# Will this change to a Trainium2 kernel pass its check?

The kernel runs 3 model parts in a row (ast, sdxl, stablelm) on the 8 cores of one Trainium2 chip. It is written with Tile and Bass and kept as a source tree under src/, which a build step joins into one file. The check builds it, runs it in the instruction-level simulator with the race detector on, and compares the outputs with a reference. The source before the change passes.

## The change

~~~diff
--- a/src/common/selfattention.py
+++ b/src/common/selfattention.py
@@ -33,7 +33,6 @@
     for name, tile in zip(("full", "shared"), mixed):
         arrival = back.send(name, tile)
     env.stream.hold_for(arrival)
-    keep_warm(env, 6)
     mixT, n = env.mem.tile("mixT", [P, kt, TOK], BF16), split.full_tiles
     bias_v = (bias_v()[:, :n], bias_v()[:, n:]) if bias_v else (None, None)
     attend.turn_full(env, back.landed["full"], mixT[:, :n], bias_v[0])
--- a/src/stablelm/attention.py
+++ b/src/stablelm/attention.py
@@ -116,14 +116,18 @@
         self.did("turned", i, last, self.s.pe, self.back, mix)
         self.need(nc.scalar, "turned", i)
         self.did("own", i, nc.scalar.copy(self.own[i][:], back), self.s.act, self.back, self.own[i])
-    def run(self):
+    def section(self, first, last):
         with Section(self.env, "lm_attend", ("pe", "act", "dve")) as self.s:
             pipeline([
                 (self.score, 0), (self.flip, 2), (lambda u: self.empty(u, True), 2), (self.top, 0), (self.weigh, 0),
-                (lambda u: self.empty(u, False), 2), (self.mix_in, 3), (self.turn, 4)], UNITS)
-def run(env, qT, kT, v, tables, out):
+                (lambda u: self.empty(u, False), 2), (self.mix_in, 3), (self.turn, 4)], UNITS, range(first, last))
+    def run(self, between):
+        self.section(0, 2)
+        between()
+        self.section(2, UNITS + 4)
+def run(env, qT, kT, v, tables, out, between):
     units, mixed = Units(env, qT, kT, v, tables), []
-    units.run()
+    units.run(between)
     for i, (n0, n1) in enumerate(TILES):
         part = env.net.region(("r0a", "r0b", "r1a")[i], CORES * PAIRS * (n1 - n0)).rearrange("p (r f) -> p r f", r=CORES)
         env.net.gather(part, units.own[i][:].rearrange("p m t -> p (m t)"), "R p f -> S p R f")
--- a/src/stablelm/layer.py
+++ b/src/stablelm/layer.py
@@ -34,7 +34,8 @@
         for which in range(3):
             self.folded.biases(which, self.cols.tile[:])
         keep_warm(env, 12)
-        outs = qkv.Projections(env, self.folded.tile, halves, self.folded.bias, t).run()
+        projections = qkv.Projections(env, self.folded.tile, halves, self.folded.bias, t)
+        outs = projections.run()
         store_y1()
-        attention.run(env, *outs, t, Output(env, self.w_o, slices, t).tile)
+        attention.run(env, *outs, t, Output(env, self.w_o, slices, t).tile, projections.finish)
 
--- a/src/stablelm/qkv.py
+++ b/src/stablelm/qkv.py
@@ -64,6 +64,11 @@
         with Section(self.env, "lm_qkv", ("pe", "act", "dve")) as self.s:
             for u in range(UNITS):
                 self.product(u, 0)
-            pipeline([(lambda u: self.product(u, 1), 0), (self.take, 0), (self.multiply, 0), (self.rotate, 2)], UNITS)
+            rotate = lambda u: u < 2 * PAIRS and self.rotate(u)
+            pipeline([(lambda u: self.product(u, 1), 0), (self.take, 0), (self.multiply, 0), (rotate, 2)], UNITS)
         return self.outs
+    def finish(self):
+        with Section(self.env, "lm_values", ("pe", "dve")) as self.s:
+            for u in range(2 * PAIRS, UNITS):
+                self.rotate(u)
 
~~~

## Review

The diff splits Projections.run into run and finish, and moves the last rotate steps, from unit 2 * PAIRS on, between two attention sections. Which tiles, PSUM banks and semaphores do product, take, multiply and rotate use in src/stablelm/qkv.py, the file of the hunk?

~~~text
$ cat -n src/stablelm/qkv.py | sed -n '1,72p'
1	from src.common.env import ACT, ALU, BF16, F32, P
2	from src.common.order import pipeline
3	from src.common.section import Section
4	from src.stablelm.config import KT, OWN, PAIRS, SLOTS, TILES, WIDE
5	UNITS = 3 * PAIRS
6	class Projections:
7	    def __init__(self, env, w, halves, bias, tables):
8	        mem, self.env, self.w, self.halves, self.bias, self.tables = env.mem, env, w, halves, bias, tables
9	        self.outs = [mem.tile("qT_rot", [P, PAIRS, WIDE], BF16), mem.tile("kT_rot", [P, PAIRS, WIDE], BF16), mem.tile("values", [P, len(TILES), PAIRS, P], BF16)]
10	        self.acc = [mem.bank_at([P, 512], F32, n) for n in range(UNITS)]
11	        self.turned = [mem.bank_at([P, 512], F32, n) for n in (6, 7)]
12	        self.plain = [mem.tile("plain", [P, WIDE], BF16) for _ in range(3)]
13	        self.by_cos, self.by_sin = ([mem.tile(name, [P, WIDE], BF16) for _ in range(3)] for name in ("by_cos", "by_sin"))
14	        self.marks = {}
15	    def did(self, name, u, instruction, steps, *tiles):
16	        self.marks[name, u] = steps.mark(instruction)
17	        steps.touch(*tiles)
18	    def need(self, engine, name, u):
19	        if (name, u) in self.marks:
20	            self.s.need(engine, self.marks[name, u])
21	    def product(self, u, half):
22	        which, m = divmod(u, PAIRS)
23	        out = self.acc[u][:, :WIDE].rearrange("p (r t) -> p r t", r=SLOTS)
24	        for k in range(KT // 2):
25	            at = half * (KT // 2) + k
26	            last = self.env.nc.tensor.matmul(out, lhsT=self.w[:, which, at, m * P : (m + 1) * P], rhs=self.halves[half][:, :SLOTS, k, :], start=at == 0, stop=at == KT - 1)
27	        if half:
28	            self.did("product", u, last, self.s.pe, self.acc[u], self.w, *(self.env.net.tiles[r] for r in ("r2a", "r2b")))
29	    def take(self, u):
30	        nc, plain = self.env.nc, self.plain[u % 3]
31	        self.need(nc.scalar, "product", u)
32	        self.need(nc.scalar, "multiplied", u - 3)
33	        self.did("taken", u, nc.scalar.activation(plain[:], self.acc[u][:, :WIDE], ACT.Identity, scale=0.125 if u < PAIRS else 1.0, bias=self.bias[:, u : u + 1]), self.s.act, self.acc[u], plain, self.bias)
34	    def multiply(self, u):
35	        if u >= 2 * PAIRS:
36	            return
37	        nc, plain, cos, sin = self.env.nc, self.plain[u % 3], self.by_cos[u % 3], self.by_sin[u % 3]
38	        self.need(nc.vector, "taken", u)
39	        self.need(nc.vector, "rotated", u - 3)
40	        nc.vector.tensor_tensor(cos[:], plain[:], self.tables.cos[:], op=ALU.mult)
41	        self.did("multiplied", u, nc.vector.tensor_tensor(sin[:], plain[:], self.tables.sin[:], op=ALU.mult), self.s.dve, plain, cos, sin, self.tables.cos, self.tables.sin)
42	    def rotate(self, u):
43	        nc, bank, (which, m) = self.env.nc, self.turned[u % 2], divmod(u, PAIRS)
44	        self.need(nc.tensor, "out", u - 2)
45	        if which < 2:
46	            cos, sin = self.by_cos[u % 3], self.by_sin[u % 3]
47	            self.need(nc.tensor, "multiplied", u)
48	            nc.tensor.matmul(bank[:, :WIDE], lhsT=self.env.ident[:], rhs=cos[:], start=True, stop=False)
49	            last = nc.tensor.matmul(bank[:, :WIDE], lhsT=self.tables.swap[:], rhs=sin[:], start=False, stop=True)
50	            self.did("rotated", u, last, self.s.pe, bank, cos, sin, self.env.ident, self.tables.swap)
51	            self.need(nc.scalar, "rotated", u)
52	            self.did("out", u, nc.scalar.copy(self.outs[which][:, m, :], bank[:, :WIDE]), self.s.act, bank, self.outs[which])
53	            return
54	        turned, plain = bank[:].bitcast(BF16)[:, : len(TILES) * P].rearrange("p (i c) -> p i c", c=P), self.plain[u % 3]
55	        self.need(nc.tensor, "taken", u)
56	        for i, (n0, n1) in enumerate(TILES):
57	            last = nc.tensor.transpose(turned[: n1 - n0, i, :], plain[:, n0:n1], self.env.ident[:])
58	        self.did("rotated", u, last, self.s.pe, bank, plain)
59	        self.need(nc.vector, "rotated", u)
60	        last_tile, n = len(TILES) - 1, TILES[-1][1] - TILES[-1][0]
61	        nc.vector.tensor_copy(self.outs[2][:, :last_tile, m, :], turned[:, :last_tile])
62	        self.did("out", u, nc.vector.tensor_copy(self.outs[2][:n, last_tile, m, :], turned[:n, last_tile]), self.s.dve, bank, self.outs[2])
63	    def run(self):
64	        with Section(self.env, "lm_qkv", ("pe", "act", "dve")) as self.s:
65	            for u in range(UNITS):
66	                self.product(u, 0)
67	            pipeline([(lambda u: self.product(u, 1), 0), (self.take, 0), (self.multiply, 0), (self.rotate, 2)], UNITS)
68	        return self.outs
~~~

The lines show banks 6 and 7 as turned, three plain tiles, and marks stored in self.marks across sections, so finish asks need for "taken" marks of lm_qkv from inside lm_values (qkv.py 16, 20, 55); whether need then waits is not shown here. The attention hunk now surrounds that work. Which banks and tiles does src/stablelm/attention.py take?

~~~text
$ cat -n src/stablelm/attention.py | sed -n '1,80p'
1	from src.common.env import ACT, ALU, AXIS, BF16, CORES, F32, HEAD, P
2	from src.common.order import pipeline
3	from src.common.section import Section
4	from src.common.warm import keep_warm
5	from src.stablelm.config import HEADS, PAIRS, TILES
6	UNITS = PAIRS * len(TILES)
7	LAST = len(TILES) - 1
8	KEYS = TILES[LAST][1]
9	FLIPPED = len(TILES) * P
10	FILLERS = 4
11	class Units:
12	    def __init__(self, env, qT, kT, v, tables):
13	        mem, self.env, self.qT, self.kT, self.v, self.tables = env.mem, env, qT, kT, v, tables
14	        self.scores = [mem.bank_at([P, 2, 512], F32, n) for n in (0, 2)]
15	        self.flips = [mem.bank_at([P, 512], F32, n) for n in (4, 5)]
16	        self.acc, self.back = mem.bank_at([P, HEADS, HEAD], F32, 6), mem.bank_at([P, 512], F32, 7)
17	        tiles = lambda n, name, shape, dtype: [mem.tile(name, shape, dtype) for _ in range(n)]
18	        self.p, self.pT, self.tops = tiles(3, "p1", [P, 2, KEYS], BF16), tiles(2, "pT1", [P, 2 * len(TILES), P], BF16), tiles(3, "top", [P, 2], F32)
19	        self.sums, self.invs = tiles(len(TILES), "sums", [P, HEADS], F32), tiles(len(TILES), "inv", [P, HEADS], F32)
20	        self.mixes, self.own = tiles(2, "mix4", [P, HEADS, HEAD], BF16), [mem.tile("mixT_own", [P, PAIRS, n1 - n0], BF16) for n0, n1 in TILES]
21	        self.marks = {}
22	    def did(self, name, u, instruction, steps, *tiles):
23	        self.marks[name, u] = steps.mark(instruction)
24	        steps.touch(*tiles)
25	    def need(self, engine, name, u):
26	        if (name, u) in self.marks:
27	            self.s.need(engine, self.marks[name, u])
28	    def score(self, u):
29	        nc, s, (i, m) = self.env.nc, self.scores[u % 2], divmod(u, PAIRS)
30	        n0, n1 = TILES[i]
31	        n = n1 - n0
32	        self.need(nc.tensor, "weighed", u - 2)
33	        for a in range(2):
34	            rows = slice(HEAD * a, HEAD * a + HEAD)
35	            out, bank = (rows, 0) if i == LAST else (slice(0, n), a)
36	            nc.tensor.matmul(s[out, bank, :n1], lhsT=self.qT[rows, m, n0:n1], rhs=self.kT[rows, m, :n1], start=True, stop=False)
37	            last = nc.tensor.matmul(s[out, bank, n0:n1], lhsT=self.env.ident[:, :n], rhs=self.tables.mask[:, :n], start=False, stop=True)
38	        self.did("scored", u, last, self.s.pe, self.qT, self.kT, self.env.ident, self.tables.mask)
39	        if u == 1:
40	            for _ in range(4):
41	                nc.tensor.matmul(self.back[:], lhsT=self.env.ident[:], rhs=self.env.fuel[:], start=True, stop=True)
42	    def top(self, u):
43	        nc, s, top, (i, _) = self.env.nc, self.scores[u % 2], self.tops[u % 3], divmod(u, PAIRS)
44	        n1, heads = TILES[i][1], slice(0, 1 if i == LAST else 2)
45	        self.need(nc.vector, "scored", u)
46	        self.did("topped", u, nc.vector.tensor_reduce(out=top[:, heads], in_=s[:, heads, :n1], axis=AXIS.X, op=ALU.max, negate=True), self.s.dve)
47	    def weigh(self, u):
48	        nc, s, p, top, (i, m) = self.env.nc, self.scores[u % 2], self.p[u % 3], self.tops[u % 3], divmod(u, PAIRS)
49	        n1 = TILES[i][1]
50	        self.need(nc.scalar, "topped", u)
51	        for a in range(1 if i == LAST else 2):
52	            at = m if i == LAST else PAIRS * m + a
53	            last = nc.scalar.activation(p[:, a, :n1], s[:, a, :n1], ACT.Exp, bias=top[:, a : a + 1], accum_out=self.sums[i][:, at : at + 1])
54	        self.did("weighed", u, last, self.s.act, s, p, top, self.sums[i])
55	    def turned(self, u):
56	        return self.flips[u % 2][:].bitcast(BF16)[:, : 2 * len(TILES) * P].rearrange("p (i t) -> p i t", t=P)
57	    def flip(self, u):
58	        nc, p, (i, _) = self.env.nc, self.p[u % 3], divmod(u, PAIRS)
59	        self.need(nc.tensor, "emptied", u - 2)
60	        for _ in range(FILLERS):
61	            nc.tensor.matmul(self.flips[u % 2][:, FLIPPED:], lhsT=self.env.ident[:], rhs=self.env.fuel[:, FLIPPED:], start=True, stop=True)
62	        self.need(nc.tensor, "weighed", u)
63	        for a in range(1 if i == LAST else 2):
64	            for j, (k0, k1) in enumerate(TILES[: i + 1]):
65	                last = nc.tensor.transpose(self.turned(u)[: k1 - k0, a * (i + 1) + j, :], p[:, a, k0:k1], self.env.ident[:])
66	        self.did("flipped", u, last, self.s.pe, self.flips[u % 2], p, self.env.fuel)
67	    def empty(self, u, act):
68	        i = u // PAIRS
69	        if (i == 1) != act:
70	            return
71	        nc, pT = self.env.nc, self.pT[u % 2]
72	        steps, engine = (self.s.act, nc.scalar) if act else (self.s.dve, nc.vector)
73	        self.need(engine, "flipped", u)
74	        self.need(engine, "mixed", u - 2)
75	        n = 2 * (i + 1) if i < LAST else LAST
76	        last = self.env.copy(pT[:, :n], self.turned(u)[:, :n], "act" if act else "dve")
77	        if i == LAST:
78	            last = self.env.copy(pT[:HEAD, n], self.turned(u)[:HEAD, n], "dve")
79	        self.did("emptied", u, last, steps, self.flips[u % 2], pT)
80	    def mix_in(self, u):
~~~

The lines show score of unit 1 writing back, bank 7, with four filler matmuls (attention.py 39-41), acc taking bank 6 (16), and no touch of s or back by score (38). The hunk's section split lies further down. Which steps read values, acc and back, and with which marks across the split?

~~~text
$ cat -n src/stablelm/attention.py | sed -n '80,140p'
80	    def mix_in(self, u):
81	        nc, pT, (i, m) = self.env.nc, self.pT[u % 2], divmod(u, PAIRS)
82	        n = TILES[i][1] - TILES[i][0]
83	        if m == 0:
84	            self.need(nc.tensor, "left", i - 1)
85	        self.need(nc.tensor, "emptied", u)
86	        for a in range(2):
87	            for j, (k0, k1) in enumerate(TILES[: i + 1]):
88	                at, queries = (j, slice(HEAD * a, HEAD * a + HEAD)) if i == LAST else (a * (i + 1) + j, slice(0, n))
89	                last = nc.tensor.matmul(self.acc[:n, PAIRS * m + a, :], lhsT=pT[: k1 - k0, at, queries], rhs=self.v[: k1 - k0, j, m, HEAD * a : HEAD * a + HEAD], start=j == 0, stop=j == i)
90	        self.did("mixed", u, last, self.s.pe, self.acc, pT, self.v)
91	        if m == PAIRS - 1:
92	            self.leave(i, n, u)
93	    def leave(self, i, n, u):
94	        nc, sums, inv, mix = self.env.nc, self.sums[i], self.invs[i], self.mixes[i % 2]
95	        self.need(nc.vector, "weighed", u)
96	        if i == LAST:
97	            for a in range(2):
98	                last = nc.vector.reciprocal(inv[:HEAD, a::2], sums[HEAD * a : HEAD * (a + 1), :PAIRS])
99	        else:
100	            last = nc.vector.reciprocal(inv[:n], sums[:n])
101	        self.did("inverse", i, last, self.s.dve, sums, inv)
102	        self.need(nc.vector, "inverse", i)
103	        self.need(nc.vector, "mixed", u)
104	        self.need(nc.vector, "turned", i - 2)
105	        self.did("left", i, nc.vector.tensor_tensor(mix[:n], self.acc[:n], inv[:n].unsqueeze(2).to_broadcast([n, HEADS, HEAD]), op=ALU.mult), self.s.dve, self.acc, inv, mix)
106	    def turn(self, u):
107	        if u % PAIRS != PAIRS - 1:
108	            return
109	        nc, i = self.env.nc, u // PAIRS
110	        n, mix = TILES[i][1] - TILES[i][0], self.mixes[i % 2]
111	        back = self.back[:].bitcast(BF16)[:, : PAIRS * n].rearrange("p (m t) -> p m t", t=n)
112	        self.need(nc.tensor, "left", i)
113	        self.need(nc.tensor, "own", i - 1)
114	        for m in range(PAIRS):
115	            last = nc.tensor.transpose(back[:, m, :], mix[:n].rearrange("q h e -> q (h e)")[:, m::PAIRS], self.env.ident[:n, :n])
116	        self.did("turned", i, last, self.s.pe, self.back, mix)
117	        self.need(nc.scalar, "turned", i)
118	        self.did("own", i, nc.scalar.copy(self.own[i][:], back), self.s.act, self.back, self.own[i])
119	    def run(self):
120	        with Section(self.env, "lm_attend", ("pe", "act", "dve")) as self.s:
121	            pipeline([
122	                (self.score, 0), (self.flip, 2), (lambda u: self.empty(u, True), 2), (self.top, 0), (self.weigh, 0),
123	                (lambda u: self.empty(u, False), 2), (self.mix_in, 3), (self.turn, 4)], UNITS)
124	def run(env, qT, kT, v, tables, out):
125	    units, mixed = Units(env, qT, kT, v, tables), []
126	    units.run()
127	    for i, (n0, n1) in enumerate(TILES):
128	        part = env.net.region(("r0a", "r0b", "r1a")[i], CORES * PAIRS * (n1 - n0)).rearrange("p (r f) -> p r f", r=CORES)
129	        env.net.gather(part, units.own[i][:].rearrange("p m t -> p (m t)"), "R p f -> S p R f")
130	        mixed.append(part.rearrange("p r (m t) -> p r m t", t=n1 - n0))
131	    for i in range(len(TILES)):
132	        keep_warm(env, 3)
133	        out(i, mixed[i])
~~~

The hunks rest on bank_at, mem.tile, Section and pipeline, each called in the printed lines of qkv.py and attention.py. Whether a later bank_at or tile frees an earlier tile is not yet shown. In which files and lines are these helpers defined, and where are the slots of plain, p1, pT1 and the attention tiles named?

~~~text
$ grep -rnE 'def (bank_at|tile|pipeline|touch|mark|need|hold_for|keep_warm)\b|class (Section|Arena|Mem)|"(plain|p1|pT1|top|mix4|mixT_own|values|by_cos|sums|inv)"' src
src/sdxl/plan.py:13:        ("kT", 2 * CORES * TOK, 2, "sdxl.qkv", "sdxl.attend"), ("values", 12 * SPLIT.width, 1, "sdxl.qkv", "sdxl.attend"), ("p", 2 * CORES * TOK, 4, "sdxl.attend", "sdxl.attend"),
src/sdxl/memory.py:5:class Memory:
src/common/warm.py:2:def keep_warm(env, n, ring="one"):
src/common/section.py:8:    def mark(self, instruction):
src/common/section.py:12:    def touch(self, *tiles):
src/common/section.py:16:class Section:
src/common/section.py:22:    def need(self, engine, mark):
src/common/arena.py:34:class Arena:
src/common/arena.py:42:    def tile(self, name, shape, dtype):
src/common/arena.py:51:    def bank_at(self, shape, dtype, place):
src/common/stream.py:82:    def hold_for(self, marker):
src/common/order.py:7:def pipeline(steps, count, ticks=None):
src/common/selfattention.py:29:        with Section(env, "values", ("pe", "act", "dve") if split.full == 2 else ("pe", "dve")) as s:
src/common/plan.py:7:    "top": (32, 6), "sums": (32, 4), "inv": (32, 4),
src/common/vectors.py:47:    def tile(self):
src/common/ownheads.py:11:        self.values = mem.tile("values", [P, TILES, split.width], BF16)
src/common/crossattend.py:14:        n, top = size(g), mem.tile("top", [TOK, 8], F32)
src/common/crossattend.py:26:        inv, sums = mem.tile("inv", [TOK, 8], F32), acc[:, GROUP * HEAD : GROUP * HEAD + n]
src/common/attend.py:16:        self.tops = [mem.tile("top", [P, 1], F32) for _ in range(4)]
src/common/attend.py:17:        self.sums, self.invs = ([mem.tile(name, [P, TILES], F32) for _ in range(self.groups)] for name in ("sums", "inv"))
src/common/attend.py:21:    def need(self, engine, name, u):
src/ast/plan.py:18:            ("kT", 2 * CORES * TOK, 1, s + "qkv", s + "attend"), ("values", 12 * SPLIT.width, 1, s + "qkv", s + "attend"), ("p", 2 * CORES * TOK, 4, s + "attend", s + "attend"),
src/stablelm/plan.py:13:        ("plain", 2 * WIDE, 3, "lm.qkv", "lm.qkv"), ("by_cos", 2 * WIDE, 3, "lm.qkv", "lm.qkv"), ("by_sin", 2 * WIDE, 3, "lm.qkv", "lm.qkv"),
src/stablelm/plan.py:15:        ("values", 2 * len(TILES) * MINE, 1, "lm.qkv", "lm.attend"),
src/stablelm/plan.py:16:        ("p1", 4 * 320, 3, "lm.attend", "lm.attend"), ("pT1", 4 * len(TILES) * P, 2, "lm.attend", "lm.attend"), ("mix4", 2 * MINE, 2, "lm.attend", "lm.attend"),
src/stablelm/plan.py:17:        ("mixT_own", 2 * PAIRS * P, 3, "lm.attend", "lm.attend"), ("y2_own", 2 * MINE, 3, "lm.attend", "lm.attend"),
src/stablelm/attention.py:18:        self.p, self.pT, self.tops = tiles(3, "p1", [P, 2, KEYS], BF16), tiles(2, "pT1", [P, 2 * len(TILES), P], BF16), tiles(3, "top", [P, 2], F32)
src/stablelm/attention.py:19:        self.sums, self.invs = tiles(len(TILES), "sums", [P, HEADS], F32), tiles(len(TILES), "inv", [P, HEADS], F32)
src/stablelm/attention.py:20:        self.mixes, self.own = tiles(2, "mix4", [P, HEADS, HEAD], BF16), [mem.tile("mixT_own", [P, PAIRS, n1 - n0], BF16) for n0, n1 in TILES]
src/stablelm/attention.py:25:    def need(self, engine, name, u):
src/stablelm/qkv.py:9:        self.outs = [mem.tile("qT_rot", [P, PAIRS, WIDE], BF16), mem.tile("kT_rot", [P, PAIRS, WIDE], BF16), mem.tile("values", [P, len(TILES), PAIRS, P], BF16)]
src/stablelm/qkv.py:12:        self.plain = [mem.tile("plain", [P, WIDE], BF16) for _ in range(3)]
src/stablelm/qkv.py:13:        self.by_cos, self.by_sin = ([mem.tile(name, [P, WIDE], BF16) for _ in range(3)] for name in ("by_cos", "by_sin"))
src/stablelm/qkv.py:18:    def need(self, engine, name, u):
src/stablelm/out.py:6:    def tile(self, i, mixed):
~~~

attention.py 80-122 shows mix_in reading v, values, at 89 with acc, and turn using back; src/stablelm/plan.py 13 gives plain the span lm.qkv to lm.qkv and 16 starts p1 in lm.attend. Bytes of plain may thus be shared with attention tiles. How does src/common/arena.py place tiles and banks?

~~~text
$ cat -n src/common/arena.py | sed -n '1,70p'
1	ALIGN = 64
2	BANK = 2048
3	RINGS = {
4	    "one": (0, 1, 2, 3, 4, 5, 6, 7),
5	    "scores": (0, 2), "turned": (4, 5), "mixed": (6, 7),
6	    "second": (4, 5),
7	    "spare": (0, 1, 2, 3),
8	    "cross": (0, 1, 2), "cross_turned": (4, 5), "cross_mixed": (6, 7),
9	    "lm_product": (0, 1, 2, 3, 4, 5), "lm_turn": (6, 7),
10	    "lm_scores": (0, 1), "lm_turned": (2, 3), "lm_mixed": (4, 5), "lm_out": (6, 7),
11	}
12	def place(buffers, stages, late):
13	    at = {name: i for i, name in enumerate(stages)}
14	    placed, offsets, ends = [], {}, []
15	    is_late = lambda key: at[buffers[key][2]] >= at[late]
16	    for key in sorted(buffers, key=lambda key: (is_late(key), -buffers[key][0])):
17	        if is_late(key) and not ends:
18	            ends.append(max(o + n for o, n, _, _ in placed))
19	        size, copies, first, last = buffers[key]
20	        size = -(-size // ALIGN) * ALIGN
21	        born, dies = at[first], at[last]
22	        assert born <= dies, key
23	        offsets[key] = []
24	        for _ in range(copies):
25	            taken = sorted((o, o + n) for o, n, b, d in placed if b <= dies and born <= d)
26	            spot = 0
27	            for lo, hi in taken:
28	                if spot + size <= lo:
29	                    break
30	                spot = max(spot, hi)
31	            placed.append((spot, size, born, dies))
32	            offsets[key].append(spot)
33	    return offsets, ends[0], max(o + n for o, n, _, _ in placed)
34	class Arena:
35	    def __init__(self, stack, tc, buffers, stages, late):
36	        self.offsets, self.early_end, self.late_end = place(buffers, stages, late)
37	        self.limits = {key: entry[0] for key, entry in buffers.items()}
38	        self.turn, self.ring_turn = dict.fromkeys(self.offsets, 0), dict.fromkeys(RINGS, 0)
39	        self.scope = ""
40	        self.pool = stack.enter_context(tc.sbuf_pool(name="arena", bufs=1))
41	        self.psum = stack.enter_context(tc.psum_pool(name="banks", bufs=1))
42	    def tile(self, name, shape, dtype):
43	        key = (self.scope, name) if (self.scope, name) in self.offsets else ("", name)
44	        size = 4 if "32" in str(dtype) else 2
45	        for n in shape[1:]:
46	            size *= n
47	        assert size <= self.limits[key], (key, size, self.limits[key])
48	        spots = self.offsets[key]
49	        self.turn[key] += 1
50	        return self.pool.tile(shape, dtype, name=name, offset=spots[(self.turn[key] - 1) % len(spots)])
51	    def bank_at(self, shape, dtype, place):
52	        return self.psum.tile(shape, dtype, name="bank%d" % place, offset=BANK * place)
53	    def bank(self, shape, dtype, ring="one"):
54	        places = RINGS[ring]
55	        self.ring_turn[ring] += 1
56	        return self.psum.tile(shape, dtype, name=ring, offset=BANK * places[(self.ring_turn[ring] - 1) % len(places)])
~~~

arena.py 25-31 lets buffers share bytes when their stage spans do not meet, and 50 hands the offsets so placed to the SBUF tiles, while 52 puts a bank at BANK * place. The table helps decide which bytes of plain meet tiles born in lm.attend. What are the sizes, copies, stages and order there?

~~~text
$ cat -n src/stablelm/plan.py | sed -n '1,45p'
1	from src.common.env import P, TOK
2	from src.stablelm.config import D, KT, MINE, OWN, PAIRS, SRC, TILES, WIDE
3	STAGES = ["lm." + s for s in ("norm", "qkv", "attend")]
4	def buffers():
5	    setup = "ast1.up"
6	    table = (
7	        ("cols", 4 * 6, 1, "setup", "lm.qkv"), ("packed", 2 * P, 1, "setup", "lm.qkv"), ("bias", 4 * 6, 1, "lm.norm", "lm.qkv"),
8	        ("g_b", 2 * 4 * KT, 1, "setup", "lm.qkv"), ("gains", 4 * 2 * KT, 1, "sdxl.gate_up", "lm.qkv"),
9	        ("folded", 2 * 3 * KT * MINE, 1, "sdxl.gate_up", "lm.qkv"), ("scaled", 4 * MINE, 3, "sdxl.gate_up", "lm.qkv"),
10	        ("pick", 2 * (2 * P + OWN), 1, setup, "lm.attend"), ("swap", 2 * P, 1, setup, "lm.qkv"), ("mask32", 4 * P, 1, setup, "sdxl.norm"), ("mask", 2 * P, 1, setup, "lm.attend"),
11	        ("cosT", 2 * WIDE, 1, setup, "lm.qkv"), ("sinT", 2 * WIDE, 1, setup, "lm.qkv"), ("angles", 128, 1, "setup", "sdxl.norm"), ("wide", 16 * P, 1, setup, "sdxl.cq"),
12	        ("x2", 2 * D, 1, "sdxl.down", "lm.attend"), ("z", 2 * SRC, 1, "lm.norm", "lm.norm"), ("zT", 2 * KT * OWN, 1, "lm.norm", "lm.qkv"),
13	        ("plain", 2 * WIDE, 3, "lm.qkv", "lm.qkv"), ("by_cos", 2 * WIDE, 3, "lm.qkv", "lm.qkv"), ("by_sin", 2 * WIDE, 3, "lm.qkv", "lm.qkv"),
14	        ("qT_rot", 2 * PAIRS * WIDE, 1, "lm.qkv", "lm.attend"), ("kT_rot", 2 * PAIRS * WIDE, 1, "lm.qkv", "lm.attend"),
15	        ("values", 2 * len(TILES) * MINE, 1, "lm.qkv", "lm.attend"),
16	        ("p1", 4 * 320, 3, "lm.attend", "lm.attend"), ("pT1", 4 * len(TILES) * P, 2, "lm.attend", "lm.attend"), ("mix4", 2 * MINE, 2, "lm.attend", "lm.attend"),
17	        ("mixT_own", 2 * PAIRS * P, 3, "lm.attend", "lm.attend"), ("y2_own", 2 * MINE, 3, "lm.attend", "lm.attend"),
18	    )
19	    return {("lm", name): rest for name, *rest in table}
~~~

plan.py 13 gives plain one stage, and 16 puts p1 and pT1 into the next; WIDE and the offsets that decide a meeting are not printed there. Banks 6 and 7 carry turned (qkv.py 11) and acc and back (attention.py 16). How does src/common/section.py order a section with its tiles, its semaphores, and a mark from an earlier section?

~~~text
$ cat -n src/common/section.py | sed -n '1,60p'
1	class Steps:
2	    def __init__(self, env, name):
3	        self.env, self.sem, self.count, self.released, self.touched = env, env.semaphore(name), 0, {}, {}
4	    def did(self, instruction):
5	        instruction.then_inc(self.sem, 1)
6	        self.count += 1
7	        return self.count
8	    def mark(self, instruction):
9	        return self, self.did(instruction)
10	    def wait(self, engine, step):
11	        engine.wait_ge(self.sem, step)
12	    def touch(self, *tiles):
13	        self.touched.update({id(tile): (tile, self.count) for tile in tiles})
14	    def release(self, *tiles, at=None):
15	        self.released.setdefault((self.sem, at or self.count), []).extend(tile[:] for tile in tiles)
16	class Section:
17	    def __init__(self, env, name, engines):
18	        self.env, self.name, self.done = env, name, {}
19	        self.steps = {e: Steps(env, e) for e in engines}
20	        for engine, steps in self.steps.items():
21	            setattr(self, engine, steps)
22	    def need(self, engine, mark):
23	        steps, step = mark
24	        if steps in self.steps.values():
25	            steps.wait(engine, step)
26	    def __enter__(self):
27	        self.critical = self.env.tc.tile_critical(name=self.name, done=self.done)
28	        self.critical.__enter__()
29	        return self
30	    def __exit__(self, *error):
31	        for steps in self.steps.values():
32	            for tile, step in steps.touched.values():
33	                steps.release(tile, at=step)
34	            for key, tiles in steps.released.items():
35	                self.done.setdefault(key, []).extend(tiles)
36	            self.done.setdefault((steps.sem, steps.count), [])
37	        return self.critical.__exit__(*error)
~~~

section.py 24 drops a wait whose mark belongs to an earlier section, and 26-37 leave cross-section order to tile_critical with a done table that lists touched tiles; back is untouched in score of unit 1. Tile must therefore decide how turned on bank 7 follows back. Where does lib/concourse define tile_critical, release and overlap at an offset?

~~~text
$ grep -rnE 'def tile_critical|class .*[Cc]ritical|def .*(release|overlap|evict)|[Oo]verlapping|released tile|use.after|deadlock' lib/concourse
(library or docs, not printed)
~~~

The result pointed to tile_rust.pyi, line 849, for tile_critical, and to line 729 for releases, without their rules. The decisive rule is what Tile does when turned, an older tile at an offset, is used after a newer tile there was used. Which pages of docs state how tiles at one offset, and slots within a critical section, wait on each other?

~~~text
$ grep -rnE 'offset=|tile_critical|older tile|earlier tile|last (use|access)|overlapp|deadlock' docs
(library or docs, not printed)
~~~

The result pointed to docs/trainium-docs/programming-models/02-tile.md, lines 48-65 for tiles at an offset and 118-154 for critical sections; it says offset tiles may overlap and the first write to one is held until older ones under it are no longer used. What happens there to an earlier tile that is used again after a later tile on its bytes was written?

~~~text
$ cat -n docs/trainium-docs/programming-models/02-tile.md | sed -n '46,68p'
(library or docs, not printed)
~~~

Line 48 of 02-tile.md answers: the first write of a newer tile waits for the last use of earlier tiles on its bytes. So back's write in score of unit 1 waits for turned on bank 7, last used by rotate of unit 5 in finish. Can Tile issue the later section first?

~~~text
$ cat -n docs/trainium-docs/programming-models/02-tile.md | sed -n '92,158p'
(library or docs, not printed)
~~~

By 02-tile.md 110 the default scheduler need not keep the traced order: a free engine gets the ready instruction of highest priority, mostly the earliest traced. So finish could perhaps go first, unless src/ fixes the traced order. Where does src/ set up a schedule, a priority, or the semaphores behind env.semaphore of section.py 3, and does one line force traced order?

~~~text
$ grep -rnE 'schedul|priority|TileContext|def semaphore|alloc_semaphore|in_order|reuse_waits|tile_critical|auto_bufs|fence' src
src/main.py:2:from src import schedule
src/main.py:10:        schedule.run(stack, tc, ins, outs)
src/schedule.py:20:    stack.enter_context(tc.manual_schedule())
src/common/section.py:27:        self.critical = self.env.tc.tile_critical(name=self.name, done=self.done)
src/common/stream.py:26:        self.sems = [env.tc.alloc_semaphore("stream%d" % i) for i in range(in_flight)]
src/common/stream.py:39:        with env.tc.tile_critical(name="stream", done={(sem, 16 * len(copies)): [slot[:]]}):
src/common/small.py:20:        env, sem = self.env, self.env.tc.alloc_semaphore(self.name)
src/common/small.py:21:        with env.tc.tile_critical(name=self.name, done={(sem, 16 * len(self.loads)): [t[:] for t in self.tiles]}):
src/common/env.py:21:    def semaphore(self, name):
src/common/env.py:23:            self.semaphores[name] = self.tc.alloc_semaphore("steps_" + name)
~~~

src/schedule.py 20 enters tc.manual_schedule, so the open question is answered as far as that line goes: the traced order is likely binding, and Tile would not be free to hoist lm_values. Its exact rule was not read. One question left for the run is whether the first lm_attend section waits for a last use of turned that is traced after it.

## Verdict

1. The change moves rotate of units 2 * PAIRS and up into lm_values, traced after the first lm_attend section (ticks 0 and 1). Before, lm_qkv ended every use of turned and plain before attention began.
2. Banks: qkv.py 11 puts turned on banks 6 and 7; attention.py 16 puts acc and back there. Score of unit 1 writes back on bank 7 (attention.py 39-41) in the first section. The older turned tile on bank 7, written in lm_qkv, is used again by finish (qkv.py 43, 57). 02-tile.md 48 makes back's first write wait for that last use.
3. schedule.py 20 enters manual_schedule, so Tile likely keeps lm_values behind the section that waits for it. The wait closes on itself: a deadlock at build.
4. SBUF: plan.py 13 ends plain in lm.qkv, 16 starts p1 in lm.attend, and arena.py 25-31 may share their bytes. Offsets were not worked out, so this stays open; it would give the same wait.
5. Dropped marks: section.py 24 skips older marks, but qkv.py 33 touches plain and attention.py 54 touches s, p, top and sums, so Tile adds those waits (02-tile.md 153).
6. Open: the removed keep_warm, the pipeline's ticks, and the exact rule of manual_schedule. Default order (02-tile.md 110) could instead hoist lm_values and pass; that weighs less.

Forecast: deadlock.

## The check

~~~text
tile_stack_ast_sdxl_stablelm.py: 45 modules, 1766 lines
E   concourse.bass_interp.DeadlockException: Deadlock detected!
E   Tile p1_4351 (needed by I-5387, InstRemoteWaitInc from src/common/section.py:28) is waiting for a slot of tag 'offset=38016 bytes=1280 bufs=1 align_bytes=32' of pool 'arena' (bufs=1); live tiles on the bytes of that tag's free slots: plain_4203.
E   If tiles on the same bytes must be live at the same time, give one of them other bytes, for example with offset= or a larger ring window.
Core 0 deadlocked waiting for tile slot p1_4351 (space=SB, bytes=163840, tag=Some("offset=38016 bytes=1280 bufs=1 align_bytes=32_arena_95")) in I-5387
(cores stuck: [0]; every core's waits and its program are in check.log)
1 failed
~~~

## Finding the cause

The run answered: Tile's scheduler stopped at the build, p1_4351 waiting for bytes still held by plain_4203, at offset 38016. The SBUF overlap from plan.py 13 and 16 fires first, and bank 7 may follow. Which users read late_end, early_end and the table from plan.py, and what bounds the room for a longer life of plain?

~~~text
$ grep -rnE 'late_end|early_end|Arena\(|buffers\(\)|LATE|late=|ring_bytes|SBUF|163840' src
src/sdxl/plan.py:4:def buffers():
src/sdxl/ffn.py:8:    env.stream.narrow(env.mem.late_end)
src/schedule.py:5:from src.common.env import BF16, F32, SBUF_BYTES, TOK, Env
src/schedule.py:16:    mem = env.mem = Arena(stack, tc, plan.buffers(), plan.stages(), plan.LATE)
src/schedule.py:17:    env.stream = Stream(env, mem.early_end, SBUF_BYTES)
src/common/arena.py:36:        self.offsets, self.early_end, self.late_end = place(buffers, stages, late)
src/common/plan.py:14:LATE = "sdxl.gate_up"
src/common/plan.py:19:def buffers():
src/common/plan.py:24:    return out | ast_plan.buffers() | sdxl_plan.buffers() | stablelm_plan.buffers()
src/common/env.py:11:SBUF_BYTES = 212736
src/ast/plan.py:4:def buffers():
src/stablelm/plan.py:4:def buffers():
~~~

The lines show schedule.py 16-17 building the arena from plan.buffers with LATE at sdxl.gate_up, giving the stream early_end to SBUF_BYTES, and sdxl/ffn.py 8 narrowing the stream to late_end. A longer life of plain may move late_end. What does src/common/plan.py add, and in which stage order?

~~~text
$ cat -n src/common/plan.py | sed -n '1,30p'
1	from src.ast import plan as ast_plan
2	from src.common.env import P
3	from src.sdxl import plan as sdxl_plan
4	from src.stablelm import plan as stablelm_plan
5	SHARED = {
6	    "ident": (2 * P, 1), "eps": (64, 2), "ones": (2 * 3 * 96, 1), "one": (2, 1), "fuel": (2 * 512, 1), "stats": (6 * 4 * 5, 2), "mv": (8, 4), "rstd": (4, 4),
7	    "top": (32, 6), "sums": (32, 4), "inv": (32, 4),
8	}
9	UNTIL = {
10	    "queries": (2 * 10 * 2 * 96, 1, "sdxl.cross"), "pT": (2 * 6 * P, 3, "sdxl.attend"),
11	    "both": (12, 1, "sdxl.attend"), "mine": (8, 1, "sdxl.attend"), "units": (2 * 15 * P, 1, "sdxl.attend"),
12	}
13	REGIONS = {"r0a": 8192, "r0b": 8192, "r1a": 4096, "r2a": 5120, "r2b": 10240} | {"r1b": 4096, "r3a": 4096, "r3b": 2560, "r4": 1024}
14	LATE = "sdxl.gate_up"
15	RESULTS = {"y0": (768, 768), "y1": (768, 1280)}
16	EXCHANGES = 36
17	def stages():
18	    return ["setup", *ast_plan.STAGES, *sdxl_plan.STAGES, *stablelm_plan.STAGES]
19	def buffers():
20	    order = stages()
21	    out = {("", name): (size, copies, order[0], order[-1]) for name, (size, copies) in SHARED.items()}
22	    out |= {("", name): (size, copies, order[0], last) for name, (size, copies, last) in UNTIL.items()}
23	    out |= {("", name): (size, 1, order[0], order[-1]) for name, size in REGIONS.items()}
24	    return out | ast_plan.buffers() | sdxl_plan.buffers() | stablelm_plan.buffers()
~~~

plan.py 7-24 shows that top, sums and inv hold their bytes from the first to the last stage, so plain never meets them; p1 is of the stablelm table. After the SBUF overlap, back in score of unit 1 stays unlisted in the first section's done table. What does 02-tile.md leave to the kernel for a tile that done omits?

~~~text
$ cat -n docs/trainium-docs/programming-models/02-tile.md | sed -n '158,190p'
(library or docs, not printed)
~~~

02-tile.md 184 answers the order: inside a manual_schedule region without engines=, as schedule.py 20 enters it, each engine keeps the written order. Line 160 says a section that omits a written tensor from done keeps its drains, which concerns back and fuel in score and ident in finish. Which calls in layer.py stand between projections.run and finish?

~~~text
$ cat -n src/stablelm/layer.py | sed -n '1,45p'
1	from src.common.vectors import Columns
2	from src.stablelm import attention, enter, qkv
3	from src.stablelm.config import CUTS, FOLD_AT, PAIRS
4	from src.stablelm.fold import Folded
5	from src.stablelm.out import Output
6	from src.stablelm.tables import Tables
7	from src.common.warm import keep_warm
8	class Layer:
9	    def __init__(self, env, small):
10	        self.env, env.mem.scope, self.folds = env, "lm", 0
11	        self.cols = Columns(env, small, {}, {n: env.ins["stablelm_" + n] for n in ("b_q", "b_k", "b_v")})
12	        self.folded, self.tables = Folded(env, small), Tables(env, small)
13	    def scoped(self, work):
14	        before, self.env.mem.scope = self.env.mem.scope, "lm"
15	        work()
16	        self.env.mem.scope = before
17	    def load_first(self):
18	        self.folded.load("qk")
19	    def load_rest(self):
20	        self.folded.load("v")
21	        self.w_o = self.env.stream.load(self.env.ins["stablelm_w_o"], CUTS, run=PAIRS)
22	    def fold_first(self):
23	        self.folded.weights()
24	        for which in range(2):
25	            self.folded.fold(which)
26	        self.scaled = self.folded.scaled()
27	    def aside(self, n, s):
28	        if n in FOLD_AT:
29	            self.folded.fold(2, FOLD_AT[n], s, self.scaled)
30	    def run(self, x, stats, send_y1):
31	        env, t, self.env.mem.scope = self.env, self.tables, "lm"
32	        halves, slices, arrival = enter.run(env, x, stats)
33	        store_y1 = send_y1(arrival)
34	        for which in range(3):
35	            self.folded.biases(which, self.cols.tile[:])
36	        keep_warm(env, 12)
37	        projections = qkv.Projections(env, self.folded.tile, halves, self.folded.bias, t)
38	        outs = projections.run()
39	        store_y1()
40	        attention.run(env, *outs, t, Output(env, self.w_o, slices, t).tile, projections.finish)
~~~

layer.py passes Output(env, self.w_o, slices, t).tile and calls store_y1 between the two parts of Projections, as the diff shows. A constructor that takes a bank or tile could stand on bytes that finish still needs. What does the constructor in src/stablelm/out.py allocate or write?

~~~text
$ cat -n src/stablelm/out.py | sed -n '1,50p'
1	from src.common.env import BF16, CORES, F32, P
2	from src.stablelm.config import D, MINE, OWN, PAIRS, TILES
3	class Output:
4	    def __init__(self, env, w_o, slices, tables):
5	        self.env, self.w_o, self.slices, self.tables = env, w_o, slices, tables
6	    def tile(self, i, mixed):
7	        env, nc, mem = self.env, self.env.nc, self.env.mem
8	        n0, n1 = TILES[i]
9	        n, ps = n1 - n0, mem.bank([P, MINE], F32, ring="lm_out")
10	        cores = range(n0 // OWN, (n1 - 1) // OWN + 1)
11	        for r in cores:
12	            at = P + n0 - OWN * r
13	            nc.tensor.matmul(ps[:n], lhsT=self.tables.pick[:, at : at + n], rhs=self.slices[:, r, :], start=r == cores[0], stop=False)
14	        for k in range(CORES * PAIRS):
15	            nc.tensor.matmul(ps[:n], lhsT=mixed[:, k // PAIRS, k % PAIRS, :], rhs=self.w_o.at(k, 0, MINE), start=False, stop=k == CORES * PAIRS - 1)
16	        own = mem.tile("y2_own", [P, MINE], BF16)
17	        nc.vector.tensor_copy(own[:n], ps[:n])
18	        every = env.net.region(("r2a", "r2b", "r3a")[i], D, rows=n).rearrange("p (r c) -> p r c", r=CORES)
19	        env.net.gather(every, own[:n], "R p c -> S p R c")
20	        nc.sync.dma_start(out=env.outs[2][n0:n1, :].rearrange("t (r c) -> t r c", r=CORES), in_=every)
~~~

sdxl/ffn.py 8 narrows the stream to late_end, which a longer life of plain can raise. Until that call the stream runs from early_end to SBUF_BYTES (schedule.py 17). How does src/common/stream.py place its slots against start and end?

~~~text
$ cat -n src/common/stream.py | sed -n '1,80p'
1	from src.common.env import BF16, P
2	from src.common.order import after
3	ALIGN = 64
4	class Weight:
5	    def __init__(self, pieces):
6	        self.pieces, self.given = pieces, []
7	    def at(self, k, c0, c1, step=1):
8	        for (k0, k1, n0, n1), view, _ in self.pieces:
9	            if k0 <= k < k1 and n0 <= c0 and c1 <= n1:
10	                return view[:, k - k0, c0 - n0 : c1 - n0 : step]
11	        raise KeyError((k, c0, c1))
12	    def slots(self, c0, c1):
13	        return [slot for (_, _, n0, n1), _, slot in self.pieces if n0 < c1 and c0 < n1]
14	    def finished(self, column):
15	        ready = [slot for (_, _, _, n1), _, slot in self.pieces if n1 <= column and slot not in self.given]
16	        self.given += ready
17	        return ready
18	class Own:
19	    def __init__(self, slot, views):
20	        self.slot, self.views = slot, views
21	    def at(self, name, k):
22	        return self.views[name][:, k, :]
23	class Stream:
24	    def __init__(self, env, base, end, in_flight=4):
25	        self.env, self.base, self.end, self.head = env, base, end, base
26	        self.sems = [env.tc.alloc_semaphore("stream%d" % i) for i in range(in_flight)]
27	        self.count, self.gates, self.between = 0, [], {}
28	    def place(self, size):
29	        size = -(-size // ALIGN) * ALIGN
30	        if self.head + size > self.end:
31	            self.head = self.base
32	        at, self.head = self.head, self.head + size
33	        return at
34	    def narrow(self, base):
35	        self.base, self.head = base, max(self.head, base)
36	    def issue(self, slot, copies, chunk=None):
37	        env, sem = self.env, self.sems[self.count % len(self.sems)]
38	        self.count += 1
39	        with env.tc.tile_critical(name="stream", done={(sem, 16 * len(copies)): [slot[:]]}):
40	            for marker in self.gates:
41	                after(env, env.tc.active_crit_inst, marker)
42	            for out, src in copies:
43	                env.nc.sync.dma_start(out=out, in_=src, **({"max_dma_last_dim": chunk} if chunk else {})).then_inc(sem, 16)
44	        self.gates = []
45	        if self.count in self.between:
46	            self.between.pop(self.count).issue(env.nc.sync)
47	    def slot(self, *shape):
48	        n = 2
49	        for size in shape:
50	            n *= size
51	        return self.env.mem.pool.tile([P, *shape], BF16, name="w", offset=self.place(n))
52	    def load(self, dram, cuts, run=None, chunk=None):
53	        kt = dram.shape[0] // P
54	        run = run or kt
55	        tiled = dram.rearrange("(r p i) n -> p r i n", p=P, i=run)
56	        pieces = []
57	        for k0, k1, n0, n1 in cuts:
58	            slot = self.slot((k1 - k0) * (n1 - n0))
59	            if run == kt:
60	                view, src = slot[:].rearrange("p (k n) -> p k n", k=k1 - k0), tiled[:, 0, k0:k1, n0:n1]
61	            else:
62	                view, src = slot[:].rearrange("p (r i n) -> p r i n", i=run, n=n1 - n0), tiled[:, k0 // run : k1 // run, :, n0:n1]
63	            self.issue(slot, [(view, src)], chunk)
64	            pieces.append(((k0, k1, n0, n1), slot[:].rearrange("p (k n) -> p k n", k=k1 - k0), slot))
65	        return Weight(pieces)
66	    def load_own(self, kt, parts):
67	        widths = {name: sum(src.shape[1] for src in sources) for name, sources in parts.items()}
68	        slot, views, copies, at = self.slot(kt * sum(widths.values())), {}, [], 0
69	        for name, sources in parts.items():
70	            views[name], c = slot[:, at : at + kt * widths[name]].rearrange("p (k n) -> p k n", k=kt), 0
71	            at += kt * widths[name]
72	            for src in sources:
73	                copies.append((views[name][:, :, c : c + src.shape[1]], src.rearrange("(p k) n -> p k n", k=kt)))
74	                c += src.shape[1]
75	        self.issue(slot, copies)
76	        return Own(slot, views)
77	    def load_again(self, dram, full, kt, n, chunk=None):
78	        slot, rest = self.slot(kt, n), dram.shape[0] - full * kt
79	        copies = [(slot[p0:p1], dram[p0 * kt : p1 * kt, :].rearrange("(p k) n -> p k n", k=kt)) for p0, p1 in ((0, 64), (64, full))]
80	        self.issue(slot, [*copies, (slot[full : full + 1, :rest, :], dram[full * kt :, :].unsqueeze(0))], chunk)
~~~

The message names plain_4203 as the live tile and p1_4351 as the waiting one. Widths decide what the table entries cost and whether p1 fills 1280 bytes. What values do WIDE, TILES, PAIRS, MINE, KT and D carry in src/stablelm/config.py?

~~~text
$ grep -rnE . src/stablelm/config.py
1:D = 2048
2:SRC = 1280
3:KT = SRC // 128
4:AGAIN = D - SRC
5:FULL = AGAIN // KT
6:OWN = 48
7:SLOTS = 7
8:TOKENS = 320
9:WIDE = SLOTS * OWN
10:HEADS = 4
11:MINE = HEADS * 64
12:PAIRS = HEADS // 2
13:TURN = 8
14:EPS = 1e-6
15:TILES = [(0, 128), (128, 256), (256, 320)]
16:NEVER = -(2.0**100)
17:FOLD_AT = {5: range(0, 3), 6: range(3, 6), 7: range(6, 9), 8: range(9, 10)}
18:EIGHTHS = ("core_a", "core_b", "hbm")
19:SHARDS = {"stablelm_w_" + n: (None, EIGHTHS) for n in "qkvo"} | {"stablelm_b_" + n: (EIGHTHS,) for n in "qkv"}
20:CUTS = [(0, D // 128, 0, MINE)]
~~~

The earlier lines answered: out.py's constructor only stores fields, stream.py wraps slots to the base, and config.py gives SLOTS 7 and OWN 48, so WIDE is 336. store_y1, called at layer.py 39 before finish, remains. Where is send_y1 built?

~~~text
$ grep -rnE 'send_y1|store_y1|y1_|def send|def store|lambda arrival' src
src/schedule.py:52:    def send_y1(arrival):
src/schedule.py:54:        def store():
src/schedule.py:58:    lm.run(y1, stats, send_y1)
src/common/headsplit.py:43:    def send(self, name, mixed):
src/common/exchange.py:14:    def send(self, out, own, behind=None, **pattern):
src/common/exchange.py:28:    def store(self, name, out, marker=None, c0=0, c1=None):
src/stablelm/layer.py:30:    def run(self, x, stats, send_y1):
src/stablelm/layer.py:33:        store_y1 = send_y1(arrival)
src/stablelm/layer.py:39:        store_y1()
~~~

schedule.py 52-58 shows send_y1 returning a nested store; its body, line 55 on, was not printed, so a bank there stays unseen. The message fits the overlap of plain and p1, and back on bank 7 awaits the same wait behind it. This run asks whether separate bytes, separate banks and complete done lists let the three sections run in the written order.

The message names p1 waiting at offset 38016 for plain. plan.py 13 ends plain in lm.qkv and line 16 starts p1 in lm.attend, so arena.py 25 gave them the same bytes. The change traced finish, which reads plain (qkv.py 57), behind the first lm_attend section, where weigh writes p1 (attention.py 53). Under manual_schedule (schedule.py 20) p1 waits for a release that comes after it. Bank 7 holds the same cycle behind it: score of unit 1 writes back (attention.py 41) while finish still uses turned. The value transposes therefore go to their own acc banks 4 and 5, which flips takes only in the second section. The split also leaves back and fuel out of the first lm_attend section's done list and ident out of that of lm_values, which would likely keep drains (02-tile.md 160); they are listed now.

~~~diff
--- a/src/stablelm/attention.py
+++ b/src/stablelm/attention.py
@@ -38,7 +38,8 @@
         self.did("scored", u, last, self.s.pe, self.qT, self.kT, self.env.ident, self.tables.mask)
         if u == 1:
             for _ in range(4):
-                nc.tensor.matmul(self.back[:], lhsT=self.env.ident[:], rhs=self.env.fuel[:], start=True, stop=True)
+                last = nc.tensor.matmul(self.back[:], lhsT=self.env.ident[:], rhs=self.env.fuel[:], start=True, stop=True)
+            self.did("warmed", u, last, self.s.pe, self.back, self.env.fuel, self.env.ident)
     def top(self, u):
         nc, s, top, (i, _) = self.env.nc, self.scores[u % 2], self.tops[u % 3], divmod(u, PAIRS)
         n1, heads = TILES[i][1], slice(0, 1 if i == LAST else 2)
--- a/src/stablelm/plan.py
+++ b/src/stablelm/plan.py
@@ -10,7 +10,7 @@
         ("pick", 2 * (2 * P + OWN), 1, setup, "lm.attend"), ("swap", 2 * P, 1, setup, "lm.qkv"), ("mask32", 4 * P, 1, setup, "sdxl.norm"), ("mask", 2 * P, 1, setup, "lm.attend"),
         ("cosT", 2 * WIDE, 1, setup, "lm.qkv"), ("sinT", 2 * WIDE, 1, setup, "lm.qkv"), ("angles", 128, 1, "setup", "sdxl.norm"), ("wide", 16 * P, 1, setup, "sdxl.cq"),
         ("x2", 2 * D, 1, "sdxl.down", "lm.attend"), ("z", 2 * SRC, 1, "lm.norm", "lm.norm"), ("zT", 2 * KT * OWN, 1, "lm.norm", "lm.qkv"),
-        ("plain", 2 * WIDE, 3, "lm.qkv", "lm.qkv"), ("by_cos", 2 * WIDE, 3, "lm.qkv", "lm.qkv"), ("by_sin", 2 * WIDE, 3, "lm.qkv", "lm.qkv"),
+        ("plain", 2 * WIDE, 3, "lm.qkv", "lm.attend"), ("by_cos", 2 * WIDE, 3, "lm.qkv", "lm.qkv"), ("by_sin", 2 * WIDE, 3, "lm.qkv", "lm.qkv"),
         ("qT_rot", 2 * PAIRS * WIDE, 1, "lm.qkv", "lm.attend"), ("kT_rot", 2 * PAIRS * WIDE, 1, "lm.qkv", "lm.attend"),
         ("values", 2 * len(TILES) * MINE, 1, "lm.qkv", "lm.attend"),
         ("p1", 4 * 320, 3, "lm.attend", "lm.attend"), ("pT1", 4 * len(TILES) * P, 2, "lm.attend", "lm.attend"), ("mix4", 2 * MINE, 2, "lm.attend", "lm.attend"),
--- a/src/stablelm/qkv.py
+++ b/src/stablelm/qkv.py
@@ -40,7 +40,7 @@
         nc.vector.tensor_tensor(cos[:], plain[:], self.tables.cos[:], op=ALU.mult)
         self.did("multiplied", u, nc.vector.tensor_tensor(sin[:], plain[:], self.tables.sin[:], op=ALU.mult), self.s.dve, plain, cos, sin, self.tables.cos, self.tables.sin)
     def rotate(self, u):
-        nc, bank, (which, m) = self.env.nc, self.turned[u % 2], divmod(u, PAIRS)
+        nc, bank, (which, m) = self.env.nc, self.turned[u % 2] if u < 2 * PAIRS else self.acc[u], divmod(u, PAIRS)
         self.need(nc.tensor, "out", u - 2)
         if which < 2:
             cos, sin = self.by_cos[u % 3], self.by_sin[u % 3]
@@ -55,7 +55,7 @@
         self.need(nc.tensor, "taken", u)
         for i, (n0, n1) in enumerate(TILES):
             last = nc.tensor.transpose(turned[: n1 - n0, i, :], plain[:, n0:n1], self.env.ident[:])
-        self.did("rotated", u, last, self.s.pe, bank, plain)
+        self.did("rotated", u, last, self.s.pe, bank, plain, self.env.ident)
         self.need(nc.vector, "rotated", u)
         last_tile, n = len(TILES) - 1, TILES[-1][1] - TILES[-1][0]
         nc.vector.tensor_copy(self.outs[2][:, :last_tile, m, :], turned[:, :last_tile])
~~~

The build likely gets past p1 and plain and past bank 7, and the kernel should pass with the values turned between the two attention sections. The main risk is a slightly higher late_end, which moves the base of the weight stream and could bring a new wait for a slot.

~~~text
tile_stack_ast_sdxl_stablelm.py: 45 modules, 1767 lines
Relative error of output 0 in the simulator: 3.851e-03
Relative error of output 1 in the simulator: 4.680e-03
Relative error of output 2 in the simulator: 4.831e-03
1 passed
~~~

The fix was run again with one part left out at a time (lines of the changed kernel):
- src/stablelm/attention.py:41: not needed, the check passes without it.
- src/stablelm/plan.py:13: needed; without it: E   concourse.bass_interp.DeadlockException: Deadlock detected!
- src/stablelm/qkv.py:43: needed; without it: E   concourse.bass_interp.DeadlockException: Deadlock detected!
- src/stablelm/qkv.py:58: not needed, the check passes without it.

What is left of the fix, which passes:

~~~diff
--- a/src/stablelm/plan.py
+++ b/src/stablelm/plan.py
@@ -10,7 +10,7 @@
         ("pick", 2 * (2 * P + OWN), 1, setup, "lm.attend"), ("swap", 2 * P, 1, setup, "lm.qkv"), ("mask32", 4 * P, 1, setup, "sdxl.norm"), ("mask", 2 * P, 1, setup, "lm.attend"),
         ("cosT", 2 * WIDE, 1, setup, "lm.qkv"), ("sinT", 2 * WIDE, 1, setup, "lm.qkv"), ("angles", 128, 1, "setup", "sdxl.norm"), ("wide", 16 * P, 1, setup, "sdxl.cq"),
         ("x2", 2 * D, 1, "sdxl.down", "lm.attend"), ("z", 2 * SRC, 1, "lm.norm", "lm.norm"), ("zT", 2 * KT * OWN, 1, "lm.norm", "lm.qkv"),
-        ("plain", 2 * WIDE, 3, "lm.qkv", "lm.qkv"), ("by_cos", 2 * WIDE, 3, "lm.qkv", "lm.qkv"), ("by_sin", 2 * WIDE, 3, "lm.qkv", "lm.qkv"),
+        ("plain", 2 * WIDE, 3, "lm.qkv", "lm.attend"), ("by_cos", 2 * WIDE, 3, "lm.qkv", "lm.qkv"), ("by_sin", 2 * WIDE, 3, "lm.qkv", "lm.qkv"),
         ("qT_rot", 2 * PAIRS * WIDE, 1, "lm.qkv", "lm.attend"), ("kT_rot", 2 * PAIRS * WIDE, 1, "lm.qkv", "lm.attend"),
         ("values", 2 * len(TILES) * MINE, 1, "lm.qkv", "lm.attend"),
         ("p1", 4 * 320, 3, "lm.attend", "lm.attend"), ("pT1", 4 * len(TILES) * P, 2, "lm.attend", "lm.attend"), ("mix4", 2 * MINE, 2, "lm.attend", "lm.attend"),
--- a/src/stablelm/qkv.py
+++ b/src/stablelm/qkv.py
@@ -40,7 +40,7 @@
         nc.vector.tensor_tensor(cos[:], plain[:], self.tables.cos[:], op=ALU.mult)
         self.did("multiplied", u, nc.vector.tensor_tensor(sin[:], plain[:], self.tables.sin[:], op=ALU.mult), self.s.dve, plain, cos, sin, self.tables.cos, self.tables.sin)
     def rotate(self, u):
-        nc, bank, (which, m) = self.env.nc, self.turned[u % 2], divmod(u, PAIRS)
+        nc, bank, (which, m) = self.env.nc, self.turned[u % 2] if u < 2 * PAIRS else self.acc[u], divmod(u, PAIRS)
         self.need(nc.tensor, "out", u - 2)
         if which < 2:
             cos, sin = self.by_cos[u % 3], self.by_sin[u % 3]
~~~

## Why

The change traces finish, which transposes plain into turned, after the first lm_attend section, where weigh writes p1 and score of unit 1 writes back on bank 7, unit 5's turned bank. By 02-tile.md, a tile placed by offset waits, at its first write, for the last use of tiles written there before. The build stopped: p1_4351 waited for bytes plain_4203 still held. With plain kept to lm.attend in plan.py and the value transposes on acc in qkv.py the check passed; with either left out it deadlocked. Those two results name no tile, so bank 7 rests on the source; no run isolates manual_schedule. Before the change and in the passing version, neither plain nor turned had a use traced after attention's first write on its bytes; in the failing one both had.

Read before the verdict: src/stablelm/qkv.py:1-72, src/stablelm/attention.py:1-80, src/stablelm/attention.py:80-140, src/common/arena.py:1-70, src/stablelm/plan.py:1-45, src/common/section.py:1-60, docs/trainium-docs/programming-models/02-tile.md:46-68, docs/trainium-docs/programming-models/02-tile.md:92-158.
